# Will this change to a Trainium2 kernel pass its check?

The kernel runs 4 model parts in a row (aimv2, gmlpb, mamba370, rnnt) on the 8 cores of one Trainium2 chip. It is written with Tile and Bass and kept as a source tree under src/, which a build step joins into one file. The check builds it, runs it in the instruction-level simulator with the race detector on, and compares the outputs with a reference. The source before the change passes.

## The change

~~~diff
--- a/src/common/exchange.py
+++ b/src/common/exchange.py
@@ -17,9 +17,8 @@
             peer = get_cc_xor_peer_info(arm.logical, rank, node_id_4=arm.node_id_4)
             if rank == 0:
                 cc.wait_entry_barrier(synchronizes=[s[0] for s in sets])
-            for sem, (buffer, parts, own) in zip(cc.sems, sets):
+            for sem, (buffer, parts) in zip(cc.sems, sets):
                 if rank == 0:
-                    k.nc.gpsimd.dma_start(out=own[0], in_=own[1])
                     cc.wait_inc(sem, len(parts) * ENGINES, acquire=[buffer])
                     continue
                 for place, src in parts:
--- a/src/common/outputs.py
+++ b/src/common/outputs.py
@@ -1,31 +1,41 @@
 from src.common import exchange
-from src.common.dims import A, AB, ABC, BF16, CORES, D, SEQ
+from src.common.dims import A, AB, ABC, BF16, CORES, D, SEQ, STEPS
 def on_first(k):
     return k.tc.If(k.core == 0)
 def gather(k, *sources):
     out = [k.nc.dram_tensor(name, [CORES, *t.shape], BF16) for name, t in sources]
-    exchange.to_first(k, *[(g[:], [(lambda rank, g=g: g[rank], t)], (g[0], t)) for g, (_, t) in zip(out, sources)])
+    exchange.to_first(k, *[(g[:], [(lambda rank, g=g: g[rank], t)]) for g, (_, t) in zip(out, sources)])
     return out
-def store(k, out, g, rows):
-    start = k.nc.sync.dma_start
-    with on_first(k):
-        start(out=out[0:480, :].rearrange("(i c j) f -> c i (j f)", c=CORES, j=SEQ), in_=g[:, 0:A, :].rearrange("c (i j) f -> c i (j f)", j=SEQ))
-        start(out=out[480:512, :].rearrange("(c r) f -> c r f", c=8), in_=g[:, A:AB, :])
-        if rows == ABC:
-            start(out=out[512:768, :].rearrange("(c r) f -> c r f", c=8), in_=g[:, AB:ABC, :])
 def gather_halves(k, y3):
     out = [k.nc.dram_tensor(f"y3_{h}", [CORES, 32, 512], BF16) for h in range(2)]
     part = lambda g, h, j: (lambda rank: g[rank, :, 128 * j:128 * j + 128], y3[32 * j:32 * j + 32, h, :])
-    own = lambda g, h: (g[0].rearrange("t (j f) -> j t f", j=4), y3[:, h, :])
-    exchange.to_first(k, *[(g[:], [part(g, h, j) for j in range(4)], own(g, h)) for h, g in enumerate(out)])
+    exchange.to_first(k, *[(g[:], [part(g, h, j) for j in range(4)]) for h, g in enumerate(out)])
     return out
-def store_halves(k, out, halves):
+def _others(out):
+    return out.rearrange("(i c j) f -> c i (j f)", c=CORES, j=SEQ)[1:]
+def store(k, out, g, own, rows):
+    start = k.nc.sync.dma_start
+    kinds = [(A, AB, 480, 512)] + [(AB, ABC, 512, 768)] * (rows == ABC)
     with on_first(k):
-        for h, g in enumerate(halves):
-            rows = out[240 * h:240 * h + 240, :].rearrange("(i c j) f -> c i (j f)", c=CORES, j=SEQ)
-            k.nc.sync.dma_start(out=rows, in_=g[:, 0:30, :].rearrange("c (i j) f -> c i (j f)", j=SEQ))
-def store_last(k, out, g):
+        start(out=out[0:480, :].rearrange("(i r) f -> i r f", i=STEPS)[:, 0:SEQ, :], in_=own[0:A, :])
+        start(out=_others(out[0:480, :]), in_=g[1:, 0:A, :].rearrange("c (i j) f -> c i (j f)", j=SEQ))
+        for lo, hi, first, last in kinds:
+            place = out[first:last, :].rearrange("(c r) f -> c r f", c=CORES)
+            start(out=place[0], in_=own[lo:hi, :])
+            start(out=place[1:], in_=g[1:, lo:hi, :])
+def store_last(k, out, g, own):
     with on_first(k):
         for n in range(2):
-            k.nc.sync.dma_start(out=out[768:1280, 512 * n:512 * n + 512].rearrange("(c r) f -> c r f", c=8), in_=g[:, D * n:D * n + D, :])
+            place = out[768:1280, 512 * n:512 * n + 512].rearrange("(c r) f -> c r f", c=CORES)
+            k.nc.sync.dma_start(out=place[0], in_=own[D * n:D * n + D, :])
+            k.nc.sync.dma_start(out=place[1:], in_=g[1:, D * n:D * n + D, :])
+def store_halves(k, out, halves, own):
+    start = k.nc.sync.dma_start
+    with on_first(k):
+        for h in range(2):
+            rows = out[240 * h:240 * h + 240, :].rearrange("(i r) f -> i r f", i=5)
+            for j in range(4):
+                start(out=rows[:, 0:SEQ, 128 * j:128 * j + 128], in_=own[32 * j:32 * j + 30, h, :])
+        for h, g in enumerate(halves):
+            start(out=_others(out[240 * h:240 * h + 240, :]), in_=g[1:, 0:30, :].rearrange("c (i j) f -> c i (j f)", j=SEQ))
 
--- a/src/rnnt/mlp.py
+++ b/src/rnnt/mlp.py
@@ -27,9 +27,10 @@
     nc, pe, act, dve, st = k.nc, k.pe, k.act, k.dve, k["rstats"]
     rows = st[:, 0:4].rearrange("p (h s) -> p s h", s=2)
     mean, spread = st[:, 4:6], st[:, 6:8]
-    warm(k, k.bank[3], 3)
+    warm(k, k.bank[3], 2)
     dve.hold(nc.tensor)
     c = pe(nc.tensor.matmul(k.bank[1][:, 0:2], k["fold4"][:], rows[:, 0], start=True, stop=True))
+    warm(k, k.bank[3], 2)
     pe.hold(nc.vector, c)
     dve(nc.vector.tensor_copy(mean, k.bank[1][:, 0:2]))
     dve.hold(nc.vector)
@@ -39,17 +40,18 @@
     dve.hold(nc.vector)
     dve.hold(nc.tensor, dve(nc.vector.tensor_tensor(spread, spread, rows[:, 1], ALU.add)))
     c = pe(nc.tensor.matmul(k.bank[1][:, 0:2], k["fold4"][:], spread, start=True, stop=True))
-    warm(k, k.bank[3], 4)
+    warm(k, k.bank[3], 3)
     act.hold(nc.vector, rstd(k, st[:, 20:22], k.bank[1][:, 0:2], [(pe, c)]))
-    for h in range(2):
-        last = nc.vector.tensor_scalar(k["rhn"][:, h, :], k["x3"][:, h, :], st[:, 4 + h:5 + h], st[:, 20 + h:21 + h], ALU.subtract, ALU.mult)
-    dve.hold(nc.tensor, dve(last))
     ps = k.bank[7][:].bitcast(BF16)
     for h in range(2):
+        c = dve(nc.vector.tensor_scalar(k["rhn"][:, h, :], k["x3"][:, h, :], st[:, 4 + h:5 + h], st[:, 20 + h:21 + h], ALU.subtract, ALU.mult))
+        dve.hold(nc.tensor, c)
         last = nc.tensor.transpose(ps[:, 128 * h:128 * h + 128], k["rhn"][:, h, :], k["ident"][:])
-    pe.hold(nc.vector, pe(last))
+    c = pe(last)
+    warm(k, k.bank[3], 3)
     g, b = column(k, "rnnt_g_m", 4), column(k, "rnnt_b_m", 4)
     view = ps[:, 0:256].rearrange("p (h j t) -> p j h t", h=2, j=4)
+    pe.hold(nc.vector, c)
     for j in range(4):
         last = nc.vector.tensor_scalar(k["rhT"][:, j], view[:, j], g[:, j:j + 1], b[:, j:j + 1], ALU.mult, ALU.add)
     return dve(last)
--- a/src/schedule.py
+++ b/src/schedule.py
@@ -39,10 +39,10 @@
     with k.tc.issue_after(arrived.ins):
         y1, first = outputs.gather(k, ("y1_all", k["y1"][:]), ("y0_first", k["y0_0"][:]))
     rest, = outputs.gather(k, ("y0_rest", k["y0_1"][:]))
-    outputs.store(k, outs[1], y1, ABC)
+    outputs.store(k, outs[1], y1, k["y1"], ABC)
     y2, = outputs.gather(k, ("y2_all", k["y2"][:]))
-    outputs.store(k, outs[0], first, ABC)
-    outputs.store_last(k, outs[0], rest)
-    outputs.store(k, outs[2], y2, AB)
-    outputs.store_halves(k, outs[3], outputs.gather_halves(k, k["y3"]))
+    outputs.store(k, outs[0], first, k["y0_0"], ABC)
+    outputs.store_last(k, outs[0], rest, k["y0_1"])
+    outputs.store(k, outs[2], y2, k["y2"], AB)
+    outputs.store_halves(k, outs[3], outputs.gather_halves(k, k["y3"]), k["y3"])
 
~~~

## Review

The change drops core 0's own copy in exchange, reads SBUF tiles directly in outputs.py, and moves warm-up matmuls and waits in mlp.py. Which files make up src/ and carry the exchange, the stores and the normalization?

~~~text
$ wc -l src/*
     1 src/NAME
    68 src/aimv2/attend.py
    91 src/aimv2/attention.py
    12 src/aimv2/config.py
    69 src/aimv2/dense.py
    28 src/aimv2/down.py
    42 src/aimv2/gate_up.py
    30 src/aimv2/loads.py
    54 src/aimv2/norm.py
    45 src/aimv2/plan.py
    56 src/aimv2/project.py
    38 src/aimv2/qkv.py
    38 src/aimv2/scores.py
   206 src/build.py
    19 src/common/arena.py
    50 src/common/consts.py
    10 src/common/dims.py
    26 src/common/exchange.py
    36 src/common/kit.py
    29 src/common/lanes.py
    17 src/common/norms.py
    30 src/common/outputs.py
    40 src/common/pe.py
    27 src/common/section.py
    44 src/common/stream.py
    44 src/common/vectors.py
     2 src/gmlpb/config.py
    76 src/gmlpb/dense_in.py
    31 src/gmlpb/dense_out.py
    34 src/gmlpb/loads.py
    25 src/gmlpb/plan.py
    29 src/gmlpb/position.py
    30 src/gmlpb/spatial.py
    26 src/main.py
     3 src/mamba370/config.py
    33 src/mamba370/link.py
    12 src/mamba370/loads.py
    58 src/mamba370/mix.py
    51 src/mamba370/own.py
    41 src/mamba370/plan.py
    49 src/mamba370/project.py
    68 src/mamba370/sequence.py
    47 src/mamba370/steps.py
    24 src/mamba370/weights.py
     2 src/rnnt/config.py
    29 src/rnnt/drive.py
    43 src/rnnt/last.py
    24 src/rnnt/loads.py
    68 src/rnnt/loop.py
    99 src/rnnt/mlp.py
    23 src/rnnt/plan.py
    47 src/schedule.py
  2124 total
~~~

The listing shows the tree, with exchange.py, outputs.py, mlp.py and schedule.py as the changed files. How does schedule.py order the sections, the gathers and the stores, and which tiles does it pass on?

~~~text
$ cat -n src/schedule.py | sed -n '1,47p'
1	from src.aimv2 import loads as aimv2_loads
2	from src.aimv2.attention import attention
3	from src.aimv2.dense import dense
4	from src.common import exchange, outputs
5	from src.common.dims import AB, ABC
6	from src.gmlpb import loads as gmlpb_loads
7	from src.gmlpb.dense_out import dense_out
8	from src.gmlpb.spatial import spatial
9	from src.mamba370 import loads as mamba_loads
10	from src.mamba370.sequence import sequence
11	from src.rnnt.last import last
12	from src.rnnt import loads as rnnt_loads
13	LOADS = [*gmlpb_loads.POSITION, *aimv2_loads.FIRST, *mamba_loads.W_IN, *aimv2_loads.DOWN[0], *gmlpb_loads.W_IN, *gmlpb_loads.W_OUT,
14	         *aimv2_loads.DOWN[1], *mamba_loads.W_OUT[0], *rnnt_loads.GATES, *mamba_loads.W_OUT[1], *rnnt_loads.DENSE]
15	SLOT = [*range(14), 1,
16	        0, 2, 3,
17	        4, 5, 6,
18	        7, 8, 9, 10, 11,
19	        12, 13, 1,
20	        0, 2,
21	        7, 8, 9, 10,
22	        11, 3,
23	        7, 8, 0, 2, 11]
24	def run(k):
25	    outs = k.outs
26	    attention(k)
27	    turn = "R e S t -> S e R t"
28	    exchange.send(k, (k["recv1a"][:], k["send1a"][:], turn), (k["recv1b"][:], k["send1b"][:], turn))
29	    dense(k)
30	    exchange.send(k, (k["recv2"][:], k["gvn"][:].rearrange("p (s f) -> p s f", s=8), "R t S f -> S t R f"))
31	    spatial(k)
32	    exchange.send(k, *[(k[f"recv3_{q}"][:], k[f"send3_{q}"][:], "R f S t -> S f R t") for q in range(2)])
33	    dense_out(k)
34	    exchange.send(k, (k["recv4"][:], k["send4"][:], "R p q l -> S p R q l"))
35	    sequence(k)
36	    exchange.send(k, *[(k[f"recv5_{f}"][:], k[f"send5_{f}"][:], "R p S l -> S p R l") for f in range(2)])
37	    last(k)
38	    arrived = k.nc.gpsimd.tensor_copy(k["ghalf"][0:1, 0:1], k["sq"][0:1, 0, 0, 0:1])
39	    with k.tc.issue_after(arrived.ins):
40	        y1, first = outputs.gather(k, ("y1_all", k["y1"][:]), ("y0_first", k["y0_0"][:]))
41	    rest, = outputs.gather(k, ("y0_rest", k["y0_1"][:]))
42	    outputs.store(k, outs[1], y1, ABC)
43	    y2, = outputs.gather(k, ("y2_all", k["y2"][:]))
44	    outputs.store(k, outs[0], first, ABC)
45	    outputs.store_last(k, outs[0], rest)
46	    outputs.store(k, outs[2], y2, AB)
47	    outputs.store_halves(k, outs[3], outputs.gather_halves(k, k["y3"]))
~~~

The listing shows exchange.py at 26 lines. How does to_first in exchange.py wait, count and order the remote copies and the own copy that the change removes?

~~~text
$ cat -n src/common/exchange.py | sed -n '1,26p'
1	from concourse import mybir
2	from concourse.replica_groups import get_cc_xor_peer_info
3	CORES = [list(range(8))]
4	ENGINES = 3 * 16 + 4 * 8
5	def send(k, *moves):
6	    with k.tc.collective(replica_groups=CORES, shared_outs=[m[0] for m in moves], sems=len(moves)) as cc:
7	        for sem, (out, src, pattern) in zip(cc.sems, moves):
8	            pattern, *sizes = pattern.split(";")
9	            how = "rearrange" if "S" in pattern.split("->")[0] else "repeat"
10	            sizes = {name: int(n) for name, n in (s.split("=") for s in sizes)}
11	            count = cc.remote_dma_broadcast_einops(out, src, remote_sem=sem, sizes=sizes or None, **{how: pattern})
12	            cc.wait_inc(sem, count, acquire=[out])
13	def to_first(k, *sets):
14	    with k.tc.collective(replica_groups=CORES, shared_outs=[s[0] for s in sets], sems=len(sets), stream="outputs", alternate_barrier_sems=True) as cc:
15	        for arm in k.tc.SwitchCoreId([mybir.EngineType.Pool], n=128):
16	            rank = arm.logical % 8
17	            peer = get_cc_xor_peer_info(arm.logical, rank, node_id_4=arm.node_id_4)
18	            if rank == 0:
19	                cc.wait_entry_barrier(synchronizes=[s[0] for s in sets])
20	            for sem, (buffer, parts, own) in zip(cc.sems, sets):
21	                if rank == 0:
22	                    k.nc.gpsimd.dma_start(out=own[0], in_=own[1])
23	                    cc.wait_inc(sem, len(parts) * ENGINES, acquire=[buffer])
24	                    continue
25	                for place, src in parts:
26	                    cc.remote_dma(place(rank), src, remote_sem=sem, pid=peer.peer_pid, routing_id=peer.peer_routing_id, dma_engine_mask=peer.peer_dma_mask)
~~~

The listing shows mlp.py at 99 lines. Which engine does each instruction of the normalization in mlp.py run on, and which holds order it?

~~~text
$ cat -n src/rnnt/mlp.py | sed -n '1,80p'
1	from src.common.dims import ACT, ALU, BF16
2	from src.common.pe import mm, warm
3	from src.common.norms import rstd
4	from src.common.vectors import column
5	HALF = 30
6	BANK = (7, 0)
7	def residual(k, h, ready):
8	    k.dve.hold(k.nc.tensor, ready)
9	    k.stream.ready(k.nc.tensor, "rwo")
10	    for kt in range(-1, 4):
11	        for j in range(4):
12	            out, cols = k.bank[BANK[h]][32 * j:32 * j + 32, 0:128], slice(128 * j, 128 * j + 128)
13	            if kt < 0:
14	                last = mm(k, out, k["ident"][0:64, HALF * h:HALF * h + 32], k["y2"][:, cols], True)
15	            else:
16	                last = mm(k, out, k["trC"][:, kt, HALF * h:HALF * h + 32], k["rwo"][:, kt, cols], False, kt == 3)
17	    return k.pe(last)
18	def statistics(k, h, count):
19	    nc, dve, x3, st = k.nc, k.dve, k["x3"], k["rstats"]
20	    k.pe.hold(nc.vector, count)
21	    dve(nc.vector.tensor_tensor(x3[:, h, :], k.bank[BANK[h]][:, 0:128], k["bo"][:], ALU.add))
22	    dve.hold(nc.vector)
23	    dve(nc.vector.bn_stats(st[:, 8 + 6 * h:14 + 6 * h], x3[:, h, :]))
24	    dve.hold(nc.vector)
25	    return dve(nc.vector.bn_aggr(st[:, 2 * h:2 * h + 2], st[:, 8 + 6 * h:14 + 6 * h]))
26	def norm(k):
27	    nc, pe, act, dve, st = k.nc, k.pe, k.act, k.dve, k["rstats"]
28	    rows = st[:, 0:4].rearrange("p (h s) -> p s h", s=2)
29	    mean, spread = st[:, 4:6], st[:, 6:8]
30	    warm(k, k.bank[3], 3)
31	    dve.hold(nc.tensor)
32	    c = pe(nc.tensor.matmul(k.bank[1][:, 0:2], k["fold4"][:], rows[:, 0], start=True, stop=True))
33	    pe.hold(nc.vector, c)
34	    dve(nc.vector.tensor_copy(mean, k.bank[1][:, 0:2]))
35	    dve.hold(nc.vector)
36	    dve(nc.vector.tensor_tensor(spread, rows[:, 0], mean, ALU.subtract))
37	    dve.hold(nc.vector)
38	    dve(nc.vector.tensor_tensor(spread, spread, spread, ALU.mult))
39	    dve.hold(nc.vector)
40	    dve.hold(nc.tensor, dve(nc.vector.tensor_tensor(spread, spread, rows[:, 1], ALU.add)))
41	    c = pe(nc.tensor.matmul(k.bank[1][:, 0:2], k["fold4"][:], spread, start=True, stop=True))
42	    warm(k, k.bank[3], 4)
43	    act.hold(nc.vector, rstd(k, st[:, 20:22], k.bank[1][:, 0:2], [(pe, c)]))
44	    for h in range(2):
45	        last = nc.vector.tensor_scalar(k["rhn"][:, h, :], k["x3"][:, h, :], st[:, 4 + h:5 + h], st[:, 20 + h:21 + h], ALU.subtract, ALU.mult)
46	    dve.hold(nc.tensor, dve(last))
47	    ps = k.bank[7][:].bitcast(BF16)
48	    for h in range(2):
49	        last = nc.tensor.transpose(ps[:, 128 * h:128 * h + 128], k["rhn"][:, h, :], k["ident"][:])
50	    pe.hold(nc.vector, pe(last))
51	    g, b = column(k, "rnnt_g_m", 4), column(k, "rnnt_b_m", 4)
52	    view = ps[:, 0:256].rearrange("p (h j t) -> p j h t", h=2, j=4)
53	    for j in range(4):
54	        last = nc.vector.tensor_scalar(k["rhT"][:, j], view[:, j], g[:, j:j + 1], b[:, j:j + 1], ALU.mult, ALU.add)
55	    return dve(last)
56	def up(k, ready):
57	    nc, pe, act, dve, bias = k.nc, k.pe, k.act, k.dve, column(k, "rnnt_b_mup", 16)
58	    dve.hold(nc.tensor, ready)
59	    k.stream.ready(nc.tensor, "rup0", "rup1", "rdn0", "rdn1")
60	    done = []
61	    for g in range(4):
62	        bank = k.bank[2 + g]
63	        for i in range(4):
64	            f = 4 * g + i
65	            for kt in range(4):
66	                last = nc.tensor.matmul(bank[:, 64 * i:64 * i + 64], k[f"rup{f // 8}"][:, kt, 128 * (f % 8):128 * (f % 8) + 128], k["rhT"][:, kt], start=kt == 0, stop=kt == 3)
67	        c = pe(last)
68	        out = k["rhid"][:, 4 * g:4 * g + 4, :]
69	        if g % 2:
70	            pe.hold(nc.vector, c)
71	            dve.hold(nc.vector)
72	            dve(nc.vector.tensor_tensor(k["rtmp"][:], bank[:, 0:256].rearrange("p (i t) -> p i t", i=4), bias[:, 4 * g:4 * g + 4].unsqueeze(2).to_broadcast([128, 4, 64]), ALU.add))
73	            dve.hold(nc.vector)
74	            done.append((dve, dve(nc.vector.tensor_scalar(out, k["rtmp"][:], 0.0, None, ALU.max))))
75	        else:
76	            pe.hold(nc.scalar, c)
77	            for i in range(4):
78	                last = nc.scalar.activation(out[:, i], bank[:, 64 * i:64 * i + 64], ACT.Relu, bias=bias[:, 4 * g + i:4 * g + i + 1])
79	            done.append((act, act(last)))
80	    return done
~~~

The listing shows lanes.py at 29 lines. What do the lane call and its hold method do with counts and waits?

~~~text
$ cat -n src/common/lanes.py | sed -n '1,29p'
1	class Lane:
2	    def __init__(self, tc, name):
3	        self.sem, self.n, self.seen = tc.alloc_semaphore(name), 0, {}
4	    def restart(self):
5	        self.n, self.seen = 0, {}
6	    def __call__(self, inst, by=1):
7	        inst.then_inc(self.sem, by)
8	        self.n += by
9	        return self.n
10	    def dma(self, inst):
11	        return self(inst, 16)
12	    def hold(self, engine, count=None):
13	        count = self.n if count is None else count
14	        if count > self.seen.get(engine.engine, 0):
15	            engine.wait_ge(self.sem, count)
16	            self.seen[engine.engine] = count
17	class Ring:
18	    def __init__(self, items):
19	        self.items, self.turn = list(items), -1
20	        self.credit = [None] * len(self.items)
21	    def take(self, *engines):
22	        self.turn += 1
23	        credit = self.credit[self.turn % len(self.items)]
24	        for lane, count in credit or ():
25	            for engine in engines:
26	                lane.hold(engine, count)
27	        return self.items[self.turn % len(self.items)]
28	    def give(self, *credit):
29	        self.credit[self.turn % len(self.items)] = credit
~~~

The listing shows outputs.py at 30 lines. Which shapes do the stores of the source before the change read and write?

~~~text
$ cat -n src/common/outputs.py | sed -n '1,30p'
1	from src.common import exchange
2	from src.common.dims import A, AB, ABC, BF16, CORES, D, SEQ
3	def on_first(k):
4	    return k.tc.If(k.core == 0)
5	def gather(k, *sources):
6	    out = [k.nc.dram_tensor(name, [CORES, *t.shape], BF16) for name, t in sources]
7	    exchange.to_first(k, *[(g[:], [(lambda rank, g=g: g[rank], t)], (g[0], t)) for g, (_, t) in zip(out, sources)])
8	    return out
9	def store(k, out, g, rows):
10	    start = k.nc.sync.dma_start
11	    with on_first(k):
12	        start(out=out[0:480, :].rearrange("(i c j) f -> c i (j f)", c=CORES, j=SEQ), in_=g[:, 0:A, :].rearrange("c (i j) f -> c i (j f)", j=SEQ))
13	        start(out=out[480:512, :].rearrange("(c r) f -> c r f", c=8), in_=g[:, A:AB, :])
14	        if rows == ABC:
15	            start(out=out[512:768, :].rearrange("(c r) f -> c r f", c=8), in_=g[:, AB:ABC, :])
16	def gather_halves(k, y3):
17	    out = [k.nc.dram_tensor(f"y3_{h}", [CORES, 32, 512], BF16) for h in range(2)]
18	    part = lambda g, h, j: (lambda rank: g[rank, :, 128 * j:128 * j + 128], y3[32 * j:32 * j + 32, h, :])
19	    own = lambda g, h: (g[0].rearrange("t (j f) -> j t f", j=4), y3[:, h, :])
20	    exchange.to_first(k, *[(g[:], [part(g, h, j) for j in range(4)], own(g, h)) for h, g in enumerate(out)])
21	    return out
22	def store_halves(k, out, halves):
23	    with on_first(k):
24	        for h, g in enumerate(halves):
25	            rows = out[240 * h:240 * h + 240, :].rearrange("(i c j) f -> c i (j f)", c=CORES, j=SEQ)
26	            k.nc.sync.dma_start(out=rows, in_=g[:, 0:30, :].rearrange("c (i j) f -> c i (j f)", j=SEQ))
27	def store_last(k, out, g):
28	    with on_first(k):
29	        for n in range(2):
30	            k.nc.sync.dma_start(out=out[768:1280, 512 * n:512 * n + 512].rearrange("(c r) f -> c r f", c=8), in_=g[:, D * n:D * n + D, :])
~~~

The five files show manual Lane waits in mlp.py and stores that will read y tiles from SBUF. Hazards named: tile bytes reused before the sync stores, banks 3 and 7 in norm, gather counts and queue order. What does warm in pe.py touch and increment?

~~~text
$ cat -n src/common/pe.py | sed -n '1,40p'
1	from src.common.dims import ALU, BF16
2	def mm(k, out, lhsT, rhs, start, stop=False):
3	    return k.nc.tensor.matmul(out, lhsT, rhs, start=start, stop=stop, skip_group_check=True)
4	def flip(k, bank, src, n, tiles, width=128):
5	    step = 1024 // tiles
6	    ps = bank[:].bitcast(BF16).rearrange("p (t n) -> p t n", n=step)
7	    for t in range(tiles):
8	        last = k.nc.tensor.transpose(ps[0:width, t, 0:n], src[:, width * t:width * t + width], k["ident"][0:n, 0:n])
9	    return ps[0:width, :, 0:n], k.pe(last)
10	def flip_out(k, out, view, count, cols=None):
11	    k.pe.hold(k.nc.vector, count)
12	    if cols is None:
13	        return k.dve(k.nc.vector.tensor_copy(out, view))
14	    tiles = view.shape[1]
15	    for t in range(tiles):
16	        last = k.nc.vector.tensor_scalar(out[:, t, :], view[:, t, :], cols[:, t:t + 1], cols[:, tiles + t:tiles + t + 1], ALU.mult, ALU.add)
17	    return k.dve(last)
18	class Feed:
19	    def __init__(self, *pieces):
20	        self.queue = list(pieces)
21	    def add(self, *pieces):
22	        self.queue += pieces
23	    def take(self, n=1):
24	        for i in range(n):
25	            while self.queue:
26	                try:
27	                    next(self.queue[0])
28	                    break
29	                except StopIteration:
30	                    self.queue.pop(0)
31	            else:
32	                return i
33	        return n
34	    def drain(self):
35	        while self.take():
36	            pass
37	def warm(k, bank, n, columns=512):
38	    for _ in range(n):
39	        last = k.nc.tensor.matmul(bank[:, 0:columns], k["ones"][:], k["ones"][:, 0:1].to_broadcast([128, columns]), start=True, stop=True)
40	    return k.pe(last)
~~~

The manual lanes in mlp.py suggest code sections outside Tile's own tracking. What does section.py declare about reads, writes and engines of a section?

~~~text
$ cat -n src/common/section.py | sed -n '1,27p'
1	from contextlib import contextmanager
2	@contextmanager
3	def section(k, name):
4	    for lane in k.lanes:
5	        lane.restart()
6	    k.stream.restart()
7	    k.used, k.early, done = {}, {}, {}
8	    with k.tc.tile_critical(name=name, done=done):
9	        yield
10	        ends = [(lane, lane.n) for lane in k.lanes if lane.n and lane not in k.loose]
11	        for tensor_name, tensor in k.used.items():
12	            for lane, count in k.early.get(tensor_name, ends):
13	                done.setdefault((lane.sem, count), []).append(tensor[:])
14	        for lane in k.lanes:
15	            if lane.n:
16	                done.setdefault((lane.sem, lane.n), [])
17	    k.used = None
18	def finished(k, names, *at):
19	    for n in [names] if isinstance(names, str) else names:
20	        k.early[n] = at
21	def behind(k):
22	    t = k["scrap"]
23	    k.dve(k.nc.vector.memset(t[0:1, 0:1], 0.0))
24	    k.act(k.nc.scalar.copy(t[32:33, 0:1], k["eps"][32:33, :]))
25	    if k.pool.n:
26	        k.pool.hold(k.nc.gpsimd)
27	        k.pool(k.nc.gpsimd.memset(t[64:65, 0:1], 0.0))
~~~

The shapes in the new stores depend on A, AB, ABC, D, SEQ and STEPS. What are their values in dims.py, and does STEPS exist there?

~~~text
$ cat -n src/common/dims.py | sed -n '1,10p'
1	from concourse import mybir
2	BF16, F32 = mybir.dt.bfloat16, mybir.dt.float32
3	ACT, ALU, AX = mybir.ActivationFunctionType, mybir.AluOpType, mybir.AxisListType
4	CORES = 8
5	LN_EXP, SILU, GELU, SIGMOID = "natural_log_exp_and_others", "silu_and_others", "gelu_apprx_tanh_and_others", "sigmoid_and_others"
6	STEPS, SEQ = 10, 6
7	A, B, C, D = 60, 4, 32, 64
8	AB, ABC, OWN = A + B, A + B + C, A + B + C + D
9	def rows_a(t, width):
10	    return t[0:480, 0:width].rearrange("(i c j) f -> c i j f", i=STEPS, c=CORES, j=SEQ)
~~~

The stores will read the tiles y0_0, y0_1, y1, y2 and y3 from SBUF. Which lines of src/ name these tiles, as allocation, writer or reader?

~~~text
$ grep -rnE '\by[0-3](_[01])?\b|y0_|"y\{|y\{' src
src/aimv2/down.py:13:    c = k.dve(k.nc.vector.tensor_tensor(k["y0_0"][:, cols], bank[0:ABC, :], k["x1_0"][:, cols], ALU.add))
src/aimv2/down.py:14:    finished(k, "y0_0", (k.dve, c))
src/aimv2/down.py:28:    finished(k, "y0_1", (k.dve, k.dve(k.nc.vector.tensor_tensor(k["y0_1"][:], bank[:], k["x1_1"][:], ALU.add))))
src/aimv2/plan.py:35:    "y0_0": (W + 12352, [ABC, DIM], BF16),
src/aimv2/plan.py:36:    "y0_1": (W + 14400, [128, 512], BF16),
src/schedule.py:40:        y1, first = outputs.gather(k, ("y1_all", k["y1"][:]), ("y0_first", k["y0_0"][:]))
src/schedule.py:41:    rest, = outputs.gather(k, ("y0_rest", k["y0_1"][:]))
src/schedule.py:42:    outputs.store(k, outs[1], y1, ABC)
src/schedule.py:43:    y2, = outputs.gather(k, ("y2_all", k["y2"][:]))
src/schedule.py:46:    outputs.store(k, outs[2], y2, AB)
src/schedule.py:47:    outputs.store_halves(k, outs[3], outputs.gather_halves(k, k["y3"]))
src/common/outputs.py:16:def gather_halves(k, y3):
src/common/outputs.py:18:    part = lambda g, h, j: (lambda rank: g[rank, :, 128 * j:128 * j + 128], y3[32 * j:32 * j + 32, h, :])
src/common/outputs.py:19:    own = lambda g, h: (g[0].rearrange("t (j f) -> j t f", j=4), y3[:, h, :])
src/gmlpb/dense_in.py:15:    x, st, xn = k["y0_0"], k["gstats"], k["gxn"]
src/gmlpb/plan.py:8:    "y1": (W + 15552, [ABC, DIM], BF16),
src/gmlpb/dense_out.py:10:        prod, y = k["prod"], k["y1"]
src/gmlpb/dense_out.py:26:        c = dve(nc.vector.tensor_tensor(y[:], k.bank[5][0:ABC, :], k["y0_0"][:, 0:512], ALU.add))
src/gmlpb/dense_out.py:27:        finished(k, "y1", (dve, c))
src/mamba370/plan.py:40:    "y2": (W + 22528, [AB, DIM], BF16),
src/mamba370/own.py:8:    nc, dve, act, y, st = k.nc, k.dve, k.act, k["y1"], k["mstats"]
src/mamba370/own.py:48:            c = k.dve(nc.vector.scalar_tensor_tensor(k["y2"][:, 512 * n:512 * n + 512], bank[0:AB, :], k["mstats"][0:AB, 5:6], k["y1"][0:AB, :], ALU.mult, ALU.add))
src/mamba370/own.py:49:            finished(k, "y2", (k.dve, c))
src/rnnt/drive.py:7:    view, c = flip(k, k.bank[7], k["y2"][0:A, 0:512], A, 4)
src/rnnt/last.py:42:        finished(k, "y3", (k.dve, end))
src/rnnt/mlp.py:14:                last = mm(k, out, k["ident"][0:64, HALF * h:HALF * h + 32], k["y2"][:, cols], True)
src/rnnt/mlp.py:96:    return dve(nc.vector.tensor_tensor(k["y3"][:], bank[:, 0:256].rearrange("p (h f) -> p h f", h=2), k["x3"][:], ALU.add))
src/rnnt/plan.py:21:    "y3": (W + 59168, [128, 2, 128], BF16),
~~~

Neither warm at pe.py line 40 (which increments pe) nor the lines that name the tiles show how Tile orders y reads. A further hazard: waits made in a SwitchCoreId arm may be taken as made on core 0. Which pages in docs/ describe SwitchCoreId, If, branch arms, collectives and the way waits inside arms count for later readers?

~~~text
$ grep -rnE 'SwitchCoreId|tc\.If|\barms?\b|collective\(|wait_entry_barrier|wait_inc|issue_after' docs
(library or docs, not printed)
~~~

The grep points, among other lines, to 02-tile.md line 155 to 180. Which rules for critical sections and later readers or writers of the same memory does the page give there?

~~~text
$ cat -n docs/trainium-docs/programming-models/02-tile.md | sed -n '150,182p'
(library or docs, not printed)
~~~

The page lines read did not decide whether waits made in other arms count for core 0 after the join, so elimination of waits across arms stays open. The new stores pair shapes such as [10, 6, f] with [60, f]; outputs.py line 19 already pairs [4, 32, 128] with [128, 128]. Does the changed kernel pass?

## Verdict

1. The change drops core 0's copies into g[0], stores y rows from SBUF, and moves warm and waits in norm.
2. Gather: the count len(parts) * ENGINES (exchange.py line 23) counts peer sends; the removed dma_start did not increment that slot. The new stores read g[1:], so the unwritten g[0] is not read.
3. Tile bytes: schedule.py lines 37 to 47 place the gathers and stores after the section last; the one instruction between is the ghalf copy. Nothing traced there overwrites the y tiles. Writers list y0_0, y0_1, y1, y2 and y3 through finished, and section.py puts the tiles used in a section into the done= of its tile_critical.
4. Rows: y3 row 6i+j of group j' goes to row 48i+j, columns 128j', as lines 19 and 25 of outputs.py did. For the others 48 = 8 * 6. Own and peer rows are disjoint.
5. Norm: every transpose follows a dve wait on its half of rhn; c is taken before warm, and pe counts only grow. Bank 3: up rewrites it on the tensor engine. Bank 7 is read through x3 before the dve waits.
6. Queue: the stores add reads of tiles that the gathers already read, so likely no new cycle.
7. Weighs most, open: a y wait on sync that Tile might wrongly drop because other arms waited; and the shape rule of dma_start. Both likely come out well.

Forecast: passes.

## The check

~~~text
tile_stack_aimv2_gmlpb_mamba370_rnnt.py: 50 modules, 1980 lines
Relative error of output 0 in the simulator: 3.386e-03
Relative error of output 1 in the simulator: 5.304e-03
Relative error of output 2 in the simulator: 7.124e-03
Relative error of output 3 in the simulator: 8.392e-03
1 passed
~~~

## What the pass rests on

The check passed with the largest relative error 8.392e-03 on output 3. The moved dve wait per half of rhn is a candidate for the wait that matters most. What are the exact changed lines around the transposes in mlp.py, and what other waits stand on the tensor engine there?

~~~text
$ cat -n src/rnnt/mlp.py | sed -n '26,58p'
26	def norm(k):
27	    nc, pe, act, dve, st = k.nc, k.pe, k.act, k.dve, k["rstats"]
28	    rows = st[:, 0:4].rearrange("p (h s) -> p s h", s=2)
29	    mean, spread = st[:, 4:6], st[:, 6:8]
30	    warm(k, k.bank[3], 2)
31	    dve.hold(nc.tensor)
32	    c = pe(nc.tensor.matmul(k.bank[1][:, 0:2], k["fold4"][:], rows[:, 0], start=True, stop=True))
33	    warm(k, k.bank[3], 2)
34	    pe.hold(nc.vector, c)
35	    dve(nc.vector.tensor_copy(mean, k.bank[1][:, 0:2]))
36	    dve.hold(nc.vector)
37	    dve(nc.vector.tensor_tensor(spread, rows[:, 0], mean, ALU.subtract))
38	    dve.hold(nc.vector)
39	    dve(nc.vector.tensor_tensor(spread, spread, spread, ALU.mult))
40	    dve.hold(nc.vector)
41	    dve.hold(nc.tensor, dve(nc.vector.tensor_tensor(spread, spread, rows[:, 1], ALU.add)))
42	    c = pe(nc.tensor.matmul(k.bank[1][:, 0:2], k["fold4"][:], spread, start=True, stop=True))
43	    warm(k, k.bank[3], 3)
44	    act.hold(nc.vector, rstd(k, st[:, 20:22], k.bank[1][:, 0:2], [(pe, c)]))
45	    ps = k.bank[7][:].bitcast(BF16)
46	    for h in range(2):
47	        c = dve(nc.vector.tensor_scalar(k["rhn"][:, h, :], k["x3"][:, h, :], st[:, 4 + h:5 + h], st[:, 20 + h:21 + h], ALU.subtract, ALU.mult))
48	        dve.hold(nc.tensor, c)
49	        last = nc.tensor.transpose(ps[:, 128 * h:128 * h + 128], k["rhn"][:, h, :], k["ident"][:])
50	    c = pe(last)
51	    warm(k, k.bank[3], 3)
52	    g, b = column(k, "rnnt_g_m", 4), column(k, "rnnt_b_m", 4)
53	    view = ps[:, 0:256].rearrange("p (h j t) -> p j h t", h=2, j=4)
54	    pe.hold(nc.vector, c)
55	    for j in range(4):
56	        last = nc.vector.tensor_scalar(k["rhT"][:, j], view[:, j], g[:, j:j + 1], b[:, j:j + 1], ALU.mult, ALU.add)
57	    return dve(last)
58	def up(k, ready):
~~~

A transpose that runs early would read rhn before the vector engine writes it. Which messages does the interpreter hold for bytes last written through another tensor or not at all, and where do they stand?

~~~text
$ grep -rnE 'potentially conflicting|uninitialized|RaceCondition' lib/concourse/bass_interp.py
(library or docs, not printed)
~~~

Whether the bytes of rhn, placed at W + 55072 with 512 bytes per partition, hold data of another tile decides the message. Which tiles of the plans lie near W + 5xxxx or span it?

~~~text
$ grep -rnE '\(W \+ (4[0-9]{4}|5[0-9]{4}|3[0-9]{4}|6[0-9]{4})|^[A-Z_0-9]+ = ' src
src/main.py:10:EIGHT = ("core_a", "core_b", "hbm")
src/aimv2/down.py:3:TILES = 22
src/aimv2/norm.py:6:ON_ACT = (4, 7)
src/aimv2/norm.py:7:ROOTS = ((0, 1), (1, 3), (3, 5), (5, 7), (7, 9), (9, 10))
src/aimv2/config.py:4:TILES = 10
src/aimv2/config.py:5:CHUNKS = [(0, 512, 3), (512, 512, 7), (1024, 256, 9)]
src/aimv2/config.py:6:BLOCKS = [(0, 512), (512, 512), (1024, 256)]
src/aimv2/config.py:7:VTILES = [(0, 4), (4, 4), (8, 2)]
src/aimv2/config.py:8:GROUPS = [(0, 4), (4, 4), (8, 2)]
src/aimv2/config.py:9:CLASSES = [(0, 0, 480, "send1a", 0, 8, 0, A), (0, 480, 32, "send1a", 0, 8, A, B), (1, 0, 256, "send1a", 0, 8, AB, C),
src/aimv2/config.py:11:GROUP_TOKENS = [(0, ABC), (ABC, D)]
src/aimv2/config.py:12:HID_GROUPS = [(0, 3), (3, 3), (6, 3), (9, 3), (12, 3), (15, 3), (18, 3), (21, 1)]
src/aimv2/plan.py:6:PLAN = {
src/aimv2/plan.py:11:    "v": (W + 31744, [128, 10, 132], BF16),
src/aimv2/plan.py:12:    "garows": (W + 34400, [8, 128], BF16),
src/aimv2/plan.py:13:    "ga": (W + 34400 + 256, [128, 8], F32),
src/aimv2/plan.py:14:    "stats1": (W + 34688, [128, 2, 16], F32),
src/aimv2/plan.py:15:    "junk": (W + 34816, [128, DIM], BF16),
src/aimv2/plan.py:16:    **{f"xn{i}": (W + 36864 + 2048 * i, [128, DIM], BF16) for i in range(XN)},
src/aimv2/plan.py:17:    **{f"xt{i}": (W + 45056 + 2048 * i, [128, DIM], BF16) for i in range(TILES)},
src/aimv2/plan.py:18:    **{f"pT{i}": (W + 38912 + 1024 * i, [128, 512], BF16) for i in range(PT)},
src/aimv2/plan.py:19:    "diag": (W + 47104, [128, 4, 128], BF16),
src/aimv2/plan.py:20:    "nmb0": (W + 48128, [128, 512], BF16),
src/aimv2/plan.py:21:    "nmb1": (W + 49152, [128, 512], BF16),
src/aimv2/plan.py:22:    "mixn": (W + 50176, [128, 4, 128], BF16),
src/aimv2/plan.py:38:    "hid": (W + 32768, [128, 22, OWN], BF16),
src/aimv2/plan.py:39:    "sg0": (W + 39808, [128, 3, OWN], BF16),
src/aimv2/plan.py:40:    "sg1": (W + 40768, [128, 3, OWN], BF16),
src/aimv2/plan.py:41:    "xo_0": (W + 59136, [ABC, DIM], BF16),
src/aimv2/plan.py:42:    "xo_1": (W + 61184, [128, 512], BF16),
src/aimv2/plan.py:43:    "gm_0": (W + 62208, [ABC, DIM], BF16),
src/aimv2/plan.py:44:    "gm_1": (W + 64256, [128, 512], BF16),
src/aimv2/dense.py:12:ISSUE = {1: "down01", 2: "win1", 3: "win0", 5: "wout1"}
src/aimv2/attention.py:13:WEIGHTS = (3, 5, 9)
src/aimv2/attention.py:14:PIECES = (0, 0, 0, 3, 3, 3, 3, 3, 4, 4)
src/aimv2/loads.py:3:ALL = slice(None)
src/aimv2/loads.py:10:FIRST = [(f"wo{j}", [128, 4, 1024], _cols("aimv2_w_o", 0, 1024, 512 * j, 512 * j + 512)) for j in range(2)]
src/aimv2/loads.py:14:DOWN = [[(f"down{n}{j}", [128, 8, 512], _down(n, j, cnt)) for j, cnt in enumerate((8, 8, 6))] for n in range(2)]
src/schedule.py:13:LOADS = [*gmlpb_loads.POSITION, *aimv2_loads.FIRST, *mamba_loads.W_IN, *aimv2_loads.DOWN[0], *gmlpb_loads.W_IN, *gmlpb_loads.W_OUT,
src/schedule.py:15:SLOT = [*range(14), 1,
(124 lines in all)
~~~

mlp.py line 48 is the wait between each rhn half and its transpose; the interpreter grep showed no bad-read message text. aimv2/plan.py line 17 shows xt tiles 2048 bytes apart from W + 45056, so xt4 and xt5 lie over rhn's bytes. Does the kernel fail without line 48?

mlp.py line 48 makes the tensor engine wait, per half h, for the vector engine's write of rhn[:, h, :] before the transpose on line 49. Without it the tensor engine's last dve wait is line 41, which the spread sum meets before rhn is written, and then come the matmul and warm. The transpose can then read rhn while its bytes were last written through another tile. The kernel should fail on a bad read of rhn, not hang.

~~~diff
--- a/src/rnnt/mlp.py
+++ b/src/rnnt/mlp.py
@@ -45,7 +45,6 @@
     ps = k.bank[7][:].bitcast(BF16)
     for h in range(2):
         c = dve(nc.vector.tensor_scalar(k["rhn"][:, h, :], k["x3"][:, h, :], st[:, 4 + h:5 + h], st[:, 20 + h:21 + h], ALU.subtract, ALU.mult))
-        dve.hold(nc.tensor, c)
         last = nc.tensor.transpose(ps[:, 128 * h:128 * h + 128], k["rhn"][:, h, :], k["ident"][:])
     c = pe(last)
     warm(k, k.bank[3], 3)
~~~

Bad read: the transpose on what was line 49 of mlp.py reads rhn before the vector engine writes it, and the message says "potentially conflicting with" or "uninitialized". A race message is the less likely outcome.

~~~text
tile_stack_aimv2_gmlpb_mamba370_rnnt.py: 50 modules, 1979 lines
E   concourse.bass_interp.WorkerRaceCondition: Worker process crashed during simulation: 1 (exit code 1), 2 (exit code 1), 3 (exit code 1), 4 (exit code 1), 5 (exit code 1), 6 (exit code 1), 7 (exit code 1), 8 (exit code 1)
E   Worker 1 raised bass_rust.RaceCondition: Single-core race (core 0)
E   WRITE(timed_kernel/rhn_3878) without proper synchronization with prior op READ(timed_kernel/rhn_3878) which is PE instruction #1993, but this WRITE is only synchronized with PE instructions through #1989.
E   Prior Instruction I-3880 :  PE Matmult out=[dt.bfloat16@bank7_set:[[1024, 128], [1, 128]]] in=[dt.bfloat16@timed_kernel/ident_103_set:[[128, 128], [1, 128]], dt.bfloat16@timed_kernel/rhn_3878_set:[[256, 128], [1, 128]]] start_tensor_calc=True stop_tensor_calc=True is_transpose=True tile_size=(128, 128) tile_position=(0, 0)  layer=timed_kernel
E   Current Instruction I-3879 : DVE TensorScalarPtr wait:S[act]>=170 out=[dt.bfloat16@timed_kernel/rhn_3878_set:[[256, 128], [1, 128]]] in=[dt.float32@timed_kernel/x3_3646_set:[[256, 128], [1, 128]], dt.float32@timed_kernel/rstats_3647_set+4:[[24, 128], [1, 1]], dt.float32@timed_kernel/rstats_3647_set+20:[[24, 128], [1, 1]]] op0=AluOpType.subtract reverse0=False op1=AluOpType.mult reverse1=False apply_transpose=False is_tensor_scalar_addr=False is_scalar_tensor_tensor=False is_tensor_tensor_scan=False negate_second_output=False  update:S[dve]++1 layer=timed_kernel
E   Prior READ AP: PhysicalAccessPattern(ap=[[256, 128], [1, 128]], offset=0, dtype=dt.bfloat16, dynamic_ap_info=None, memref='timed_kernel/rhn_3878', memsetref='timed_kernel/rhn_3878_set', shape_register=None, bass_ap=None)
E   Current WRITE AP: PhysicalAccessPattern(ap=[[256, 128], [1, 128]], offset=0, dtype=dt.bfloat16, dynamic_ap_info=None, memref='timed_kernel/rhn_3878', memsetref='timed_kernel/rhn_3878_set', shape_register=None, bass_ap=None)
E   Shadow view of prior READ:2256
E   Shadow view of current WRITE:2256
E   Prior Instruction Traceback:
E     File "test_sim_stack_aimv2_gmlpb_mamba370_rnnt.py", line 1161, in test_tile_stack_aimv2_gmlpb_mamba370_rnnt
E       _rtest()
E     File "test_sim_stack_aimv2_gmlpb_mamba370_rnnt.py", line 867, in test_tile_stack_aimv2_gmlpb_mamba370_rnnt
E       _ret = tile_stack_aimv2_gmlpb_mamba370_rnnt_kernel(tc, ins, outs)
E     File "src/main.py:26, in tile_stack_aimv2_gmlpb_mamba370_rnnt_kernel
E       schedule__run(k)
E     File "src/schedule.py:37, in schedule__run
E       rnnt_last__last(k)
E     File "src/rnnt/last.py:41, in rnnt_last__last
E       end = rnnt_mlp__mlp(k, end)
E     File "src/rnnt/mlp.py:100, in rnnt_mlp__mlp
E       return rnnt_mlp__down(k, rnnt_mlp__up(k, rnnt_mlp__norm(k)))
E     File "src/rnnt/mlp.py:48, in rnnt_mlp__norm
E       last = nc.tensor.transpose(ps[:, 128 * h:128 * h + 128], k["rhn"][:, h, :], k["ident"][:])
E   Current Instruction Traceback:
E     File "test_sim_stack_aimv2_gmlpb_mamba370_rnnt.py", line 1161, in test_tile_stack_aimv2_gmlpb_mamba370_rnnt
E       _rtest()
E     File "test_sim_stack_aimv2_gmlpb_mamba370_rnnt.py", line 867, in test_tile_stack_aimv2_gmlpb_mamba370_rnnt
E       _ret = tile_stack_aimv2_gmlpb_mamba370_rnnt_kernel(tc, ins, outs)
E     File "src/main.py:26, in tile_stack_aimv2_gmlpb_mamba370_rnnt_kernel
E       schedule__run(k)
E     File "src/schedule.py:37, in schedule__run
E       rnnt_last__last(k)
E     File "src/rnnt/last.py:41, in rnnt_last__last
E       end = rnnt_mlp__mlp(k, end)
E     File "src/rnnt/mlp.py:100, in rnnt_mlp__mlp
E       return rnnt_mlp__down(k, rnnt_mlp__up(k, rnnt_mlp__norm(k)))
E     File "src/rnnt/mlp.py:47, in rnnt_mlp__norm
E       c = dve(nc.vector.tensor_scalar(k["rhn"][:, h, :], k["x3"][:, h, :], st[:, 4 + h:5 + h], st[:, 20 + h:21 + h], common_dims__ALU.subtract, common_dims__ALU.mult))
E   caused by RuntimeError: in instruction I-3879: OpDebugInfo(OpDebugInfoData { op_name: None, tensorizer_id: None, filename: Some("tile_stack_aimv2_gmlpb_mamba370_rnnt.py"), lineno: Some(1727), bass_funcname: Some("rnnt_mlp__norm"), kernel_name: Some("test_tile_stack_aimv2_gmlpb_mamba370_rnnt:timed_kernel"), 
E   (The other workers' errors are in this exception's `raised`, and on stderr.)
1 failed
~~~

## Why

In src/rnnt/mlp.py, norm writes each half of rhn on the vector engine, and line 48, dve.hold(nc.tensor, c), makes the tensor engine wait for that write's count before it transposes the half. With line 48 deleted, for both halves at once, the passing kernel failed with a RaceCondition on rhn. The runs do not isolate the moved warm matmuls, the removed copies into g[0] or the stores from the y tiles.

The try slipped in inferring a bad-read message from the bytes that rhn shares: worker 1 raised a race between the vector write of line 47 and the transpose's prior read.

In this kernel, norm passed where each transpose stood behind a dve wait covering the write of its rhn half, one wait for both halves or one per half, and raced where that wait was deleted.

Read before the verdict: src/schedule.py:1-47, src/common/exchange.py:1-26, src/rnnt/mlp.py:1-80, src/common/lanes.py:1-29, src/common/outputs.py:1-30, src/common/pe.py:1-40, src/common/section.py:1-27, src/common/dims.py:1-10, docs/trainium-docs/programming-models/02-tile.md:150-182.
